# Will this change to a Trainium2 kernel pass its check?

The kernel runs 3 model parts in a row (fnetl, yuan, dsdec) on the 8 cores of one Trainium2 chip. It is written with Tile and Bass and kept as a source tree under src/, which a build step joins into one file. The check builds it, runs it in the instruction-level simulator with the race detector on, and compares the outputs with a reference. The source before the change passes.

## The change

~~~diff
--- a/src/common/plan.py
+++ b/src/common/plan.py
@@ -149,8 +149,8 @@
     "Y2T": ("W8", 0, (128, 8, 24, 2), bf),
     "SG3": ("W9", 0, (128, 6, 24), bf),
     "GT3": ("W2", 0, (128, 2, 6, 24), f32),
-    "FR0": ("B", 0, (128, 8, 192), bf),
-    "FR1": ("B", 3072, (128, 8, 192), bf),
+    "FR0": ("D", 0, (128, 8, 192), bf),
+    "FR1": ("D", 3072, (128, 8, 192), bf),
     "FS0": ("W9", 576, (128, 8, 24), bf),
     "FS1": ("W9", 960, (128, 8, 24), bf),
     "HID3": ("W9", 1344, (128, 6, 24), bf),
--- a/src/dsdec/loads.py
+++ b/src/dsdec/loads.py
@@ -26,6 +26,6 @@
     src = ins["dsdec_w_o"]
     out[4:4] = [Load("WO3", a["WO3"], a["WO3"][:, h, :], src[128 * h : 128 * h + 128, :]) for h in range(2)]
     wd, src = a["WDN"], ins["dsdec_w_down"]
-    out += [Load(f"WD3:{k // 3}", wd, wd[:, k, :], src[128 * k : 128 * k + 128, :]) for k in range(5)]
-    return out + [Load("WD3:1", wd, wd[: HID - 640, 5, :], src[640:HID, :])]
+    out += [Load("WD3", wd, wd[:, k, :], src[128 * k : 128 * k + 128, :]) for k in range(5)]
+    return out + [Load("WD3", wd, wd[: HID - 640, 5, :], src[640:HID, :])]
 
--- a/src/dsdec/stage_attend.py
+++ b/src/dsdec/stage_attend.py
@@ -91,10 +91,13 @@
                 p, lat = prt[:MINE, t, 32 * b : 32 * b + 32], a["LNB"][:MINE, :]
             ins = nc.tensor.matmul(out, p, lat, start=t == 0, stop=t == TILES)
     return pe.tick(ins)
-def run(kit):
+def run(kit, meanwhile):
     nc, a, pe, act, dve = kit.nc, kit.arena, kit.pe, kit.act, kit.dve
     with kit.section("dsdec_attend") as s:
         kit.stream.feed(until="WU3:3", after=(kit.pool, kit.pool.tick(nc.gpsimd.nop())))
+        for part in range(2):
+            kit.pool.tick(nc.gpsimd.memset(a[f"FR{part}"][:], 0.0))
+        s.ends(kit.pool, *a.get("FR0", "FR1"))
         placed = place_queries(kit, (0, 1))
         new_token.latent_row(kit, 5, 6)
         made = new_token.key_column(kit, 7)
@@ -103,16 +106,12 @@
         s.ends(pe, a["GQ"])
         counts = [scores(kit, half) for half in range(2)]
         s.ends(pe, *a.get(*(f"{name}{b}" for name in ("LATT", "ROTT") for b in range(MINE))))
-        pe.hold(nc.gpsimd, counts[1])
-        kit.pool.chain()
-        for part in range(2):
-            kit.pool.tick(nc.gpsimd.memset(a[f"FR{part}"][:], 0.0))
-        s.ends(kit.pool, *a.get("FR0", "FR1"))
         maximum(kit, 0, counts[0])
         turned = new_token.turned(kit, made, 7, 3)
         maximum(kit, 1, counts[1])
         dve.hold(nc.tensor, turned)
         maximum(kit, 2, new_score(kit))
+        meanwhile(s)
         done, fresh, rate = softmax(kit)
         pe.hold(nc.scalar, context(kit, done, fresh))
         dve.hold(nc.scalar)
--- a/src/dsdec/stage_out.py
+++ b/src/dsdec/stage_out.py
@@ -4,7 +4,6 @@
 def run(kit):
     nc, a, pe, act, dve = kit.nc, kit.arena, kit.pe, kit.act, kit.dve
     with kit.section("dsdec_out") as s:
-        kit.stream.feed(until="WD3:0", after=(kit.pool, kit.pool.tick(nc.gpsimd.nop())))
         turned = a.bank(2, 2 * KC * B, dtype=mybir.dt.bfloat16).rearrange("p (h k t) -> p h k t", h=2, k=KC)
         for head in range(2):
             for k in range(KC):
--- a/src/fnetl/stage_ffn.py
+++ b/src/fnetl/stage_ffn.py
@@ -88,7 +88,7 @@
     with kit.section("fnetl_even_up") as s:
         folds = FoldHalves(kit, ("WK", range(KD)))
         up(kit, EVEN, (4, 5, 6, 7), lambda m: folds.steps(2))
-        kit.stream.feed(until="WQ", after=(pe, 3))
+        kit.stream.feed(until="WV", after=(pe, 2))
         nc.scalar.preload_act_table_set(norm.TABLES)
         s.ends_all(pe, act)
         s.last()
--- a/src/schedule.py
+++ b/src/schedule.py
@@ -90,7 +90,7 @@
     stage_queries.run(kit)
     send(scatter_tokens(a["QS"][:], a["GQ"][:]))
     stage_cache.turn(kit, 1, (1, 2, 3, 6, 7))
-    stage_attend.run(kit)
+    stage_attend.run(kit, lambda s: stage_finish.summed(kit, s, 0))
     kit.tc.no_sync_barrier()
     contexts = [scatter_rows(a["CTX"][32 * b : 32 * b + 16, :], a["GC"][8 * b : 8 * b + 8]) for b in range(3)]
     rows = rows_to_root(kit, 1, a["Y1R"][:], lambda rows: rows.rearrange("t (h f) -> (t h) f", h=2))
@@ -98,6 +98,7 @@
     products = [gather(flat(a[f"OS{h}"]), a[f"GO{h}"][:]) for h in range(2)]
     with kit.exchange.over(*(part.dst for part in (*contexts, *products, rows, *sums))):
         send(*contexts)
+        stage_finish.second(kit)
         stage_out.run(kit)
         kit.exchange.start(*products)
         stage_finish.run(kit)
--- a/src/yuan/attend.py
+++ b/src/yuan/attend.py
@@ -83,25 +83,29 @@
         p.raw(j)
     s.ends(pe, *a.get("GZ", "WK", "WQ"))
     p.scale_tables()
-    for j in range(4):
-        p.product(j)
-    folds.steps(KZ)
+    p.product(0)
+    p.product(1)
+    folds.steps(2)
+    p.product(2)
+    folds.steps(2)
+    p.product(3)
     p.turn(0)
     p.turn(1)
     p.turn_leaves(0, act)
     p.turn_leaves(1, act)
     p.rates(4)
     p.turn(2)
+    folds.steps(2)
     p.turn_leaves(2, act)
-    dve.hold(nc.tensor, p.by_block)
-    act.hold(nc.tensor, p.rates_out)
-    dve.hold(nc.tensor, folds.added[-1])
-    p.values(0)
-    p.values_leave(0, act)
+    folds.steps(2)
     act.hold(nc.tensor, p.turned[1][1])
     dve.hold(nc.tensor, p.products[2])
     heads[0].score()
+    dve.hold(nc.tensor, folds.added[-1])
+    act.hold(nc.tensor, p.rates_out)
+    p.values(0)
     heads[0].maxima()
+    p.values_leave(0, act)
     p.turn(3)
     p.turn_leaves(3, dve)
     heads[0].exponentials()
--- a/src/yuan/stage_finish.py
+++ b/src/yuan/stage_finish.py
@@ -2,14 +2,21 @@
 from src.common import fold
 from src.yuan.config import KZ, ROWS
 ADD = mybir.AluOpType.add
+BANKS = (7, 4)
+def summed(kit, s, part):
+    fold.receive(kit, s, f"IN{part}", BANKS[part], first=True)
+def second(kit):
+    with kit.section("yuan_fold") as s:
+        summed(kit, s, 1)
+        s.last()
+        s.ends(kit.pe, kit.arena["CB"])
+        s.ends_all(kit.pe)
 def run(kit):
     nc, a, pe, act, dve = kit.nc, kit.arena, kit.pe, kit.act, kit.dve
     with kit.section("yuan_finish") as s:
-        y, full = a["Y1T"], [fold.receive(kit, s, f"IN{part}", part, first=True) for part in range(2)]
-        kit.stream.feed(until="WD3:1", after=(pe, 2))
+        y = a["Y1T"]
         for part in range(2):
-            bank = a.bank(part, 320).rearrange("p (m t) -> p m t", m=KZ)
-            pe.hold(nc.vector, full[part])
+            bank = a.bank(BANKS[part], 320).rearrange("p (m t) -> p m t", m=KZ)
             n = dve.tick(nc.vector.tensor_tensor(y[:, :, :, part], bank, a["X2"][:, KZ * part : KZ * part + KZ, :], ADD))
         dve.hold(nc.tensor, n)
         rows = a.bank(2, 1024, rows=2 * ROWS, dtype=mybir.dt.bfloat16)
@@ -17,6 +24,7 @@
             both = y[:, j].rearrange("p t h -> p (t h)")
             ins = nc.tensor.transpose(rows[:, 128 * j : 128 * j + 128], both, a["CB"][:, :128])
         pe.hold(nc.scalar, pe.tick(ins))
+        kit.stream.feed(until="WD3", after=(pe, pe.n))
         act.tick(nc.scalar.copy(a["Y1R"][:], rows))
         s.ends(act, a["Y1R"])
         s.last()
~~~

## Review

The change moves FR0 and FR1 from region B to region D and reorders loads, folds and zeroing. Which tiles does the plan place in regions B and D, at which offsets, near the changed lines?

~~~text
$ cat -n src/common/plan.py | sed -n '81,160p'
81	    "WQ": ("B", 0, (128, 16, 256), bf),
82	    "WK": ("B", 8192, (128, 16, 256), bf),
83	    "WV": ("B", 16384, (128, 16, 256), bf),
84	    "WO": ("B", 24576, (128, 2, 2048), bf),
85	    "WDN": ("C", 0, (128, 6, 2048), bf),
86	    "ZR": ("W12", 0, (128, 8, 40), bf),
87	    "LNZ": ("K", 4960, (128, 80), f32),
88	    "RATEZ": ("W9", 0, (128, 8, 40), f32),
89	    "CRS": ("W1", 0, (128, 2, 320), f32),
90	    "GZ": ("C", 2560, (128, 8, 320), bf),
91	    "GZC": ("C", 7680, (128, 8, 320), bf),
92	    "PTT": ("D", 0, (128, 2, 3, 320), bf),
93	    "V": ("D", 3840, (128, 3, 256), bf),
94	    "P": ("D", 5376, (128, 2, 3, 320), bf),
95	    "QK": ("D", 9216, (128, 4, 320), bf),
96	    "AB0": ("D", 11776, (128, 2, 2, 320), bf),
97	    "AB1": ("W6", 0, (128, 2, 2, 320), bf),
98	    "MIX": ("D", 14336, (128, 2, 320), bf),
99	    "X2": ("W1", 0, (128, 16, 40), f32),
100	    "GT": ("W2", 0, (128, 2, 2, 320), bf),
101	    "RATE": ("W7", 0, (128, 8, 40), f32),
102	    "SQ2": ("W2", 2560, (128, 16, 40), bf),
103	    "H2T0": ("W2", 3840, (128, 8, 40), bf),
104	    "H2T1": ("W2", 4480, (128, 8, 40), bf),
105	    "HID": ("W6", 0, (128, 6, 320), bf),
106	    "SG": ("W9", 0, (128, 2, 320), bf),
107	    "Y1T": ("W8", 0, (128, 8, 40, 2), bf),
108	    "Y1R": ("W11", 0, (80, 1024), bf),
109	    "XM": ("W11", 0, (128, 16, 24), bf),
110	    "P240": ("W7", 0, (128, 8, 24), bf),
111	    "P241": ("W7", 384, (128, 8, 24), bf),
112	    "WG3": ("A", 0, (128, 16, 684), bf),
113	    "WU3": ("A", 21888, (128, 16, 684), bf),
114	    "LATT0": ("B", 0, (128, 4, 1024), bf),
115	    "LATT1": ("B", 8192, (128, 4, 1024), bf),
116	    "LATT2": ("B", 16384, (128, 4, 1024), bf),
117	    "ROTT0": ("B", 24576, (128, 1024), bf),
118	    "ROTT1": ("B", 26624, (128, 1024), bf),
119	    "ROTT2": ("B", 28672, (128, 1024), bf),
120	    "WQ3": ("D", 0, (128, 16, 384), bf),
121	    "WKV": ("W14", 0, (128, 16, 72), bf),
122	    "LAT0": ("F", 0, (128, 8, 512), bf),
123	    "LAT1": ("F", 8192, (128, 8, 512), bf),
124	    "LAT2": ("F", 16384, (128, 8, 512), bf),
125	    "ROT0": ("F", 24576, (128, 8, 64), bf),
126	    "ROT1": ("F", 25600, (128, 8, 64), bf),
127	    "ROT2": ("F", 26624, (128, 8, 64), bf),
128	    "WUK": ("H", 0, (128, 4, 256), bf),
129	    "WUV": ("H", 2048, (128, 4, 256), bf),
130	    "WUKT": ("B", 30720, (128, 2, 512), bf),
131	    "WO3": ("H", 4096, (128, 2, 2048), bf),
132	    "GX0": ("W2", 0, (128, 8, 192), bf),
133	    "GX1": ("W2", 3072, (128, 8, 192), bf),
134	    "X3T": ("W12", 0, (128, 16, 24), bf),
135	    "GO0": ("OUT", 0, (128, 8, 192), bf),
136	    "GO1": ("OUT", 3072, (128, 8, 192), bf),
137	    "SQQ": ("W9", 0, (128, 16, 24), bf),
138	    "HQ0": ("W9", 768, (128, 8, 24), bf),
139	    "HQ1": ("W9", 1152, (128, 8, 24), bf),
140	    "X4": ("W1", 0, (128, 16, 24), f32),
141	    "DR": ("W2", 0, (128, 576), f32),
142	    "SQ3": ("W2", 2560, (128, 16, 24), bf),
143	    "H3T": ("W2", 3840, (128, 16, 24), bf),
144	    "PR": ("W6", 0, (128, 1040), bf),
145	    "PRT": ("W6", 2080, (128, 9, 96), bf),
146	    "CTX": ("W6", 3808, (128, 512), bf),
147	    "OS0": ("W7", 0, (128, 8, 24), bf),
148	    "OS1": ("W7", 384, (128, 8, 24), bf),
149	    "Y2T": ("W8", 0, (128, 8, 24, 2), bf),
150	    "SG3": ("W9", 0, (128, 6, 24), bf),
151	    "GT3": ("W2", 0, (128, 2, 6, 24), f32),
152	    "FR0": ("B", 0, (128, 8, 192), bf),
153	    "FR1": ("B", 3072, (128, 8, 192), bf),
154	    "FS0": ("W9", 576, (128, 8, 24), bf),
155	    "FS1": ("W9", 960, (128, 8, 24), bf),
156	    "HID3": ("W9", 1344, (128, 6, 24), bf),
157	    "Y2R0": ("W11", 0, (48, 512), bf),
158	    "Y2R1": ("W11", 2048, (48, 512), bf),
159	    "QS": ("OUT", 0, (24, 1224), bf),
160	    "GQ": ("OUT", 2464, (24, 1224), bf),
~~~

Lines 152 and 153 of src/common/plan.py put FR0 and FR1 at B 0 and 3072, over LATT0; in D the same 6144 bytes lie under WQ3 (D 0), and schedule.py line 90 runs stage_queries before attend. Which banks does attend use?

~~~text
$ cat -n src/dsdec/stage_attend.py | sed -n '1,80p'
1	from concourse import mybir
2	from src.common.constants import BLOCKS
3	from src.dsdec import new_token
4	from src.dsdec.config import B, HEAD_ROW, KC, MINE, TILES
5	ACTF, ALU, AX, BF = mybir.ActivationFunctionType, mybir.AluOpType, mybir.AxisListType, mybir.dt.bfloat16
6	ROWS = 96
7	def place_queries(kit, banks):
8	    nc, a, pe, act, dve = kit.nc, kit.arena, kit.pe, kit.act, kit.dve
9	    out = []
10	    for head in range(2):
11	        turned = a.bank(banks[head], (KC + 1) * B, dtype=BF).rearrange("p (k t) -> p k t", t=B)
12	        for k in range(KC + 1):
13	            rows = 128 if k < KC else 64
14	            first = HEAD_ROW * head + 128 * k
15	            ins = nc.tensor.transpose(turned[:rows, k, :], a["GQ"][:, first : first + rows], a["CB"][:B, :B])
16	        line, engine = (act, nc.scalar) if head else (dve, nc.vector)
17	        copy = nc.scalar.copy if head else nc.vector.tensor_copy
18	        pe.hold(engine, pe.tick(ins))
19	        place = a["QP"][:, :, :, 0:16].rearrange("p k b (r h) -> p k b r h", h=2)[:, :, :, :, head]
20	        copy(place[:, 0:KC], turned[:, 0:KC, :].rearrange("p k (b r) -> p k b r", b=MINE))
21	        last = copy(place[:64, KC], turned[:64, KC, :].rearrange("p (b r) -> p b r", b=MINE))
22	        out.append((line, line.tick(last)))
23	    return out
24	def scores(kit, half):
25	    nc, a = kit.nc, kit.arena
26	    cols = slice(512 * half, 512 * half + 512)
27	    for k in range(KC + 1):
28	        for b in range(MINE):
29	            q, keys = (a["QP"][:, k, b, :], a[f"LATT{b}"][:, k, cols]) if k < KC else (a["QP"][:64, k, b, :], a[f"ROTT{b}"][:64, cols])
30	            out = a.bank(half, 512)[32 * b : 32 * b + 32, :]
31	            ins = nc.tensor.matmul(out, q, keys, start=k == 0, stop=k == KC)
32	    return kit.pe.tick(ins)
33	def new_score(kit):
34	    nc, a, pe = kit.nc, kit.arena, kit.pe
35	    for k in range(KC + 1):
36	        for b in range(MINE):
37	            rows = 128 if k < KC else 64
38	            out = a.bank(2, 1)[32 * b : 32 * b + 32, :]
39	            ins = nc.tensor.matmul(out, a["QP"][:rows, k, b, :], a["LNT"][:rows, k, b : b + 1], start=k == 0, stop=k == KC)
40	    return pe.tick(ins)
41	def maximum(kit, i, count):
42	    kit.pe.hold(kit.nc.vector, count)
43	    bank = kit.arena.bank(i, 512 if i < 2 else 1, rows=ROWS)
44	    kit.dve.tick(kit.nc.vector.tensor_reduce(kit.arena["STAT"][:ROWS, 16 + i : 17 + i], bank, AX.X, ALU.max))
45	def softmax(kit):
46	    nc, a, pe, act, dve = kit.nc, kit.arena, kit.pe, kit.act, kit.dve
47	    stat = a["STAT"]
48	    top, total = stat[:ROWS, 16:19], stat[:ROWS, 24:27]
49	    low, whole, rate = (stat[:ROWS, 32 + j : 33 + j] for j in range(3))
50	    banks = [a.bank(0, 512, rows=ROWS), a.bank(1, 512, rows=ROWS), a.bank(2, 1, rows=ROWS)]
51	    dve.chain()
52	    dve.hold(nc.scalar, dve.tick(nc.vector.tensor_reduce(low, top, AX.X, ALU.max, negate=True)))
53	    done = []
54	    for i, bank in enumerate(banks):
55	        cols = slice(512 * i, 512 * i + 512) if i < 2 else slice(1024, 1025)
56	        ins = nc.scalar.activation(a["PR"][:ROWS, cols], bank, ACTF.Exp, bias=low, accum_out=total[:, i : i + 1])
57	        done.append(act.tick(ins))
58	    act.hold(nc.vector, done[2])
59	    dve.tick(nc.vector.tensor_reduce(whole, total, AX.X, ALU.add))
60	    dve.chain()
61	    dve.tick(nc.vector.reciprocal(rate, whole))
62	    fresh = dve.tick(nc.vector.tensor_scalar_mul(a["PD"][:ROWS, :], a["CB"][:ROWS, BLOCKS : BLOCKS + 3], a["PR"][:ROWS, 1024:1025]))
63	    return done, fresh, rate
64	def context(kit, done, fresh):
65	    nc, a, pe, act, dve = kit.nc, kit.arena, kit.pe, kit.act, kit.dve
66	    ident, prt = a["CB"], a["PRT"]
67	    moved = []
68	    for half in range(2):
69	        act.hold(nc.tensor, done[half])
70	        turned = a.bank(3 + half, 4 * ROWS, dtype=BF)
71	        for t in range(4):
72	            at = 128 * (4 * half + t)
73	            ins = nc.tensor.transpose(turned[:, ROWS * t : ROWS * t + ROWS], a["PR"][:ROWS, at : at + 128], ident[:ROWS, :ROWS])
74	        line, engine = (act, nc.scalar) if half else (dve, nc.vector)
75	        copy = nc.scalar.copy if half else nc.vector.tensor_copy
76	        pe.hold(engine, pe.tick(ins))
77	        moved.append((line, line.tick(copy(prt[:, 4 * half : 4 * half + 4, :].rearrange("p t r -> p (t r)"), turned))))
78	    dve.hold(nc.tensor, fresh)
79	    last = a.bank(5, ROWS, rows=MINE, dtype=BF)
80	    pe.hold(nc.vector, pe.tick(nc.tensor.transpose(last, a["PD"][:ROWS, :], ident[:ROWS, :ROWS])))
~~~

Which files define the section, its ends, hold and tick?

~~~text
$ grep -rnE 'def |^class ' src/common
src/common/evacuate.py:2:def by_receiver(kit, s, blocks, banks, product, *, per_part, tokens, part=0, made=0, after_pair=None, after_part=None):
src/common/norm.py:4:def over(ap, blocks):
src/common/norm.py:6:def along(ap, tokens):
src/common/norm.py:8:def column_sum(kit, total, src, *, first=True, last=True):
src/common/norm.py:13:def inverse_rms(kit, total, tokens, width, rows=128, place=None):
src/common/norm.py:20:def centered(kit, full, banks, sums, gain, *, tokens, width=1024, places=("VB", "VS", "CV", "SQ"), rates=None, meanwhile=None):
src/common/norm.py:24:    def out(line, copy, to, h):
src/common/section.py:1:class Section:
src/common/section.py:2:    def __init__(self, kit, name):
src/common/section.py:5:    def __enter__(self):
src/common/section.py:13:    def ends(self, line, *tensors):
src/common/section.py:15:    def ends_all(self, *lines):
src/common/section.py:18:    def at(self, sem, value, tensors):
src/common/section.py:20:    def last(self):
src/common/section.py:26:    def __exit__(self, *exc):
src/common/kit.py:6:class Kit:
src/common/kit.py:7:    def __init__(self, tc, ins, outs):
src/common/kit.py:19:    def section(self, name):
src/common/arena.py:5:class Arena:
src/common/arena.py:6:    def __init__(self, nc):
src/common/arena.py:18:    def __getitem__(self, name):
src/common/arena.py:28:    def get(self, *names):
src/common/arena.py:30:    def bank(self, i, cols, *, rows=128, at=0, dtype=mybir.dt.float32):
src/common/lines.py:1:class Line:
src/common/lines.py:2:    def __init__(self, tc, engine, name):
src/common/lines.py:6:    def tick(self, instruction):
src/common/lines.py:10:    def hold(self, engine, count=None):
src/common/lines.py:12:    def chain(self):
src/common/stream.py:5:def kilobytes(load):
src/common/stream.py:7:class Stream:
src/common/stream.py:8:    def __init__(self, tc):
src/common/stream.py:17:    def enter(self, section):
src/common/stream.py:19:    def plan(self, *lists):
src/common/stream.py:22:    def feed(self, size=None, *, until=None, after=None):
src/common/stream.py:31:    def aside(self, engine, loads, lane):
src/common/stream.py:37:    def start(self, load):
src/common/stream.py:47:    def close(self):
src/common/stream.py:54:    def hold(self, engine, *keys):
src/common/constants.py:16:def tables():
src/common/constants.py:27:def own_masks(kit, row):
(71 lines in all)
~~~

The stage order has the queries before attend, and WQ3 sits under the new place of FR0 and FR1. Where does the queries stage read WQ3, and with which engine and section end?

~~~text
$ cat -n src/dsdec/stage_queries.py | sed -n '1,80p'
1	from concourse import mybir
2	from src.common import norm
3	from src.common.constants import vec
4	from src.dsdec.config import B, D, DOWN, HEAD_ROW, KD, LATENT, SCALE
5	ACTF, MULT = mybir.ActivationFunctionType, mybir.AluOpType.mult
6	HALF = KD // 2
7	HEADS = ((0, 128), (192, 128), (128, 64), (320, 64))
8	class Queries:
9	    def __init__(self, kit):
10	        self.kit, a = kit, kit.arena
11	        self.heads = a.bank(2, len(HEADS) * B).rearrange("p (j t) -> p j t", j=len(HEADS))
12	        self.down, self.total, self.rows = a.bank(3, DOWN, rows=B), a.bank(7, B), a.bank(6, 1, rows=B)
13	    def enter(self, s, part):
14	        kit, nc, a, pe, act, dve = self.kit, self.kit.nc, self.kit.arena, self.kit.pe, self.kit.act, self.kit.dve
15	        m, total = slice(HALF * part, HALF * part + HALF), a.bank(part, HALF * B)
16	        for r in range(8):
17	            ins = nc.tensor.matmul(total, a["CB"][:, :128], a[f"GX{part}"][:, r, :], start=r == 0, stop=r == 7)
18	        pe.hold(nc.vector, pe.tick(ins))
19	        s.ends(pe, a[f"GX{part}"])
20	        x, gain = total.rearrange("p (m t) -> p m t", m=HALF), norm.along(vec(kit, "dsdec_g_a", m.start, HALF), B)
21	        self.scaled = dve.tick(nc.vector.tensor_tensor(a[f"HQ{part}"][:], x, gain, MULT))
22	        dve.hold(nc.scalar, self.scaled)
23	        self.squared = act.tick(nc.scalar.activation(a["SQQ"][:, m, :], x, ACTF.Square))
24	        act.tick(nc.scalar.copy(a["X3T"][:, m, :], x))
25	    def products(self, part, *js):
26	        nc, a = self.kit.nc, self.kit.arena
27	        for j in js:
28	            first, count = HEADS[j]
29	            for k in range(HALF):
30	                w = a["WQ3"][:, HALF * part + k, first : first + count]
31	                ins = nc.tensor.matmul(
32	                    self.heads[:count, j, :], w, a[f"HQ{part}"][:, k, :],
33	                    start=part == j == k == 0, stop=part == 1 and k == HALF - 1, skip_group_check=True,
34	                )
35	        return ins
36	    def columns(self, part):
37	        nc, a = self.kit.nc, self.kit.arena
38	        for k in range(HALF):
39	            w = a["WKV"][:, HALF * part + k, :]
40	            ins = nc.tensor.matmul(self.down, a[f"HQ{part}"][:, k, :], w, start=part == k == 0, stop=part == 1 and k == HALF - 1)
41	        return ins
42	    def sums(self, part):
43	        nc, a = self.kit.nc, self.kit.arena
44	        squares = a["SQQ"][:, HALF * part : HALF * part + HALF, :]
45	        self.kit.act.hold(nc.tensor, self.squared)
46	        ins = norm.column_sum(self.kit, self.total, squares, first=part == 0, last=part == 1)
47	        known = self.kit.pe.tick(ins)
48	        for k in range(HALF):
49	            ins = nc.tensor.matmul(self.rows, squares[:, k, :], a["ONES_B"][:, 0:1], start=part == k == 0, stop=part == 1 and k == HALF - 1)
50	        return known, self.kit.pe.tick(ins)
51	def first(kit):
52	    a, pe, act, dve = kit.arena, kit.pe, kit.act, kit.dve
53	    with kit.section("dsdec_enter") as s:
54	        q = Queries(kit)
55	        q.enter(s, 0)
56	        dve.hold(kit.nc.tensor, q.scaled)
57	        q.products(0, 0, 1, 2, 3)
58	        q.columns(0)
59	        q.sums(0)
60	        s.last()
61	        s.ends(pe, *a.get("CB", "WQ3", "WKV", "HQ0", "SQQ", "ONES_B"))
62	        s.ends(act, *a.get("SQQ", "X3T"))
63	        s.ends(dve, *a.get("HQ0", "VECB"))
64	        s.ends_all(pe, act, dve)
65	def run(kit):
66	    nc, a, pe, act, dve = kit.nc, kit.arena, kit.pe, kit.act, kit.dve
67	    with kit.section("dsdec_queries") as s:
68	        q = Queries(kit)
69	        q.enter(s, 1)
70	        dve.hold(nc.tensor, q.scaled)
71	        q.products(1, 0)
72	        summed, summed_rows = q.sums(1)
73	        full = pe.tick(q.products(1, 1, 2, 3))
74	        pe.hold(nc.scalar, summed)
75	        known, rate = norm.inverse_rms(kit, q.total, B, D)
76	        pe.hold(nc.scalar, summed_rows)
77	        log, rate_rows = a["STAT"][:B, 52:53], a["STAT"][:B, 53:54]
78	        act.tick(nc.scalar.activation(log, q.rows, ACTF.Ln, bias=a["EPS"][:B], scale=1.0 / D))
79	        act.chain()
80	        act.tick(nc.scalar.activation(rate_rows, log, ACTF.Exp, scale=-0.5))
~~~

stage_queries.py lines 30 and 31 read WQ3 on the tensor engine. The attend file's lines 10 to 39 and 43 show banks 0 to 2 used, 3 to 5 in context at 70 and 79. The rest of the stage was not shown. Which banks does context finish in, and what surrounds the place where the change puts meanwhile?

~~~text
$ cat -n src/dsdec/stage_attend.py | sed -n '80,140p'
80	    pe.hold(nc.vector, pe.tick(nc.tensor.transpose(last, a["PD"][:ROWS, :], ident[:ROWS, :ROWS])))
81	    moved.append((dve, dve.tick(nc.vector.tensor_copy(prt[:MINE, TILES, :], last))))
82	    for t in range(TILES + 1):
83	        if t % 4 == 0:
84	            line, count = moved[t // 4]
85	            line.hold(nc.tensor, count)
86	        for b in range(MINE):
87	            out = a.bank(6, 512)[32 * b : 32 * b + 32, :]
88	            if t < TILES:
89	                p, lat = prt[:, t, 32 * b : 32 * b + 32], a[f"LAT{b}"][:, t, :]
90	            else:
91	                p, lat = prt[:MINE, t, 32 * b : 32 * b + 32], a["LNB"][:MINE, :]
92	            ins = nc.tensor.matmul(out, p, lat, start=t == 0, stop=t == TILES)
93	    return pe.tick(ins)
94	def run(kit):
95	    nc, a, pe, act, dve = kit.nc, kit.arena, kit.pe, kit.act, kit.dve
96	    with kit.section("dsdec_attend") as s:
97	        kit.stream.feed(until="WU3:3", after=(kit.pool, kit.pool.tick(nc.gpsimd.nop())))
98	        placed = place_queries(kit, (0, 1))
99	        new_token.latent_row(kit, 5, 6)
100	        made = new_token.key_column(kit, 7)
101	        for line, count in placed:
102	            line.hold(nc.tensor, count)
103	        s.ends(pe, a["GQ"])
104	        counts = [scores(kit, half) for half in range(2)]
105	        s.ends(pe, *a.get(*(f"{name}{b}" for name in ("LATT", "ROTT") for b in range(MINE))))
106	        pe.hold(nc.gpsimd, counts[1])
107	        kit.pool.chain()
108	        for part in range(2):
109	            kit.pool.tick(nc.gpsimd.memset(a[f"FR{part}"][:], 0.0))
110	        s.ends(kit.pool, *a.get("FR0", "FR1"))
111	        maximum(kit, 0, counts[0])
112	        turned = new_token.turned(kit, made, 7, 3)
113	        maximum(kit, 1, counts[1])
114	        dve.hold(nc.tensor, turned)
115	        maximum(kit, 2, new_score(kit))
116	        done, fresh, rate = softmax(kit)
117	        pe.hold(nc.scalar, context(kit, done, fresh))
118	        dve.hold(nc.scalar)
119	        act.tick(nc.scalar.mul(a["CTX"][:ROWS, :], a.bank(6, 512, rows=ROWS), rate))
120	        s.ends(act, a["CTX"])
121	        s.last()
122	        s.ends(pe, *a.get("QP", "CB", "LNB", "M3", "KT", "LNT", "PR", "PD", "PRT", "LAT0", "LAT1", "LAT2"))
123	        s.ends(act, *a.get("QP", "DR", "STAT", "EPS", "PR", "PRT"))
124	        s.ends(dve, *a.get("QP", "KT", "LNB", "GCR", "LNT", "STAT", "PR", "PD", "PRT", "CB"))
125	        s.ends_all(pe, act, dve)
~~~

The listing of src/common placed Section in src/common/section.py, from line 1. How does a section state when tensors are free?

~~~text
$ cat -n src/common/section.py | sed -n '1,40p'
1	class Section:
2	    def __init__(self, kit, name):
3	        self.kit, self.done = kit, {}
4	        self.guard = kit.tc.tile_critical(name=name, done=self.done)
5	    def __enter__(self):
6	        for line in self.kit.lines:
7	            line.n = 0
8	        self.kit.arena.touched.clear()
9	        self.kit.arena.used.clear()
10	        self.kit.stream.enter(self)
11	        self.guard.__enter__()
12	        return self
13	    def ends(self, line, *tensors):
14	        self.at(line.sem, line.n, tensors)
15	    def ends_all(self, *lines):
16	        for line in lines:
17	            self.ends(line, *(self.kit.arena.banks[i] for i in sorted(self.kit.arena.touched)))
18	    def at(self, sem, value, tensors):
19	        self.done.setdefault((sem, value), []).extend(t[:] for t in tensors)
20	    def last(self):
21	        for line in self.kit.lines:
22	            if line.n:
23	                line.chain()
24	                line.tick(line.engine.nop())
25	                self.at(line.sem, line.n, ())
26	    def __exit__(self, *exc):
27	        self.kit.stream.close()
28	        listed = {t.name for tensors in self.done.values() for t in tensors}
29	        missing = {name for name in self.kit.arena.used if self.kit.arena.placed[name].name not in listed}
30	        assert exc[0] or not missing, f"done= leaves out {sorted(missing)}: the section would drain"
31	        for line in self.kit.lines:
32	            assert exc[0] or not line.n or (line.sem, line.n) in self.done, "last() is missing"
33	        return self.guard.__exit__(*exc)
~~~

The change calls fold.receive from src/yuan/stage_finish.py with banks 7 and 4, bank 7 inside the attend section. The listing of src/common was cut before the rest of the files, such as fold. What does the fold file contain, line by line?

~~~text
$ grep -rnE . src/common/fold.py
1:from concourse import mybir
2:def part_view(kit, part, blocks):
3:    return kit.arena[f"OUT{part}"][:].rearrange("p s (m t) -> p s m t", m=blocks)
4:def start(kit, bank, residual):
5:    identity = kit.arena["CB"][:, :128] if residual.dtype == mybir.dt.bfloat16 else kit.arena["IDF"][:]
6:    return kit.nc.tensor.matmul(kit.arena.bank(bank, residual.free_size()), identity, residual, start=True, stop=False)
7:def receive(kit, s, place, bank, *, first=False, cols=slice(0, 320), last=True):
8:    nc, a, got = kit.nc, kit.arena, kit.arena[place]
9:    for r in range(8):
10:        out = a.bank(bank, cols.stop - cols.start)
11:        ins = nc.tensor.matmul(out, a["CB"][:, :128], got[:, r, cols], start=first and r == 0, stop=r == 7)
12:    count = kit.pe.tick(ins)
13:    if last:
14:        s.ends(kit.pe, got)
15:    return count
~~~

The change shows the vector engine in stage_finish.py reading the banks that fold.receive line 11 writes. stage_attend.py in dsdec passes banks 5, 6, 7 and 3 to new_token at lines 99, 100 and 112, and the change writes bank 7 after maximum of new_score. Which engine reads bank 7 last in new_token, and which counts does it return?

~~~text
$ grep -rnE . src/dsdec/new_token.py
1:from concourse import mybir
2:from src.common.layout import cols
3:from src.dsdec.config import B, DOWN, HEAD_ROW, KC, LATENT, MINE
4:ACTF, ALU, BF = mybir.ActivationFunctionType, mybir.AluOpType, mybir.dt.bfloat16
5:FIRST = 7 * DOWN
6:def latent_row(kit, first_bank, rest_bank):
7:    nc, a, pe, act, dve = kit.nc, kit.arena, kit.pe, kit.act, kit.dve
8:    down = a["GQ"][:, 2 * HEAD_ROW :]
9:    first, rest = a.bank(first_bank, FIRST, rows=MINE), a.bank(rest_bank, DOWN, rows=MINE)
10:    for r in range(8):
11:        out = first[:, DOWN * r : DOWN * r + DOWN] if r < 7 else rest
12:        ins = nc.tensor.matmul(out, a["CB"][:B, r:B:8], down, start=True, stop=True)
13:    pe.hold(nc.scalar, pe.tick(ins))
14:    total, log, rate = a["STAT"][:MINE, 48:50], a["STAT"][:MINE, 50:51], a["STAT"][:MINE, 51:52]
15:    pieces = ((slice(0, FIRST), first), (slice(FIRST, LATENT), rest[:, : LATENT - FIRST]))
16:    for j, (at, piece) in enumerate(pieces):
17:        act.tick(nc.scalar.activation(a["DR"][:MINE, at], piece, ACTF.Square, accum_out=total[:, j : j + 1]))
18:    act.hold(nc.vector)
19:    dve.hold(nc.scalar, dve.tick(nc.vector.tensor_reduce(rate, total, mybir.AxisListType.X, ALU.add)))
20:    act.tick(nc.scalar.activation(log, rate, ACTF.Ln, bias=a["EPS"][:MINE], scale=1.0 / LATENT))
21:    act.chain()
22:    act.hold(nc.vector, act.tick(nc.scalar.activation(rate, log, ACTF.Exp, scale=-0.5)))
23:    for at, piece in pieces:
24:        ins = nc.vector.scalar_tensor_tensor(a["LNB"][:MINE, at], piece, rate, a["GCR"][:, at], ALU.mult, ALU.mult)
25:    return dve.tick(ins)
26:def key_column(kit, bank):
27:    nc, a, pe, dve = kit.nc, kit.arena, kit.pe, kit.dve
28:    out = a.bank(bank, B, rows=64, dtype=BF)
29:    key = a["GQ"][:, 2 * HEAD_ROW + DOWN - 64 :]
30:    pe.hold(nc.vector, pe.tick(nc.tensor.transpose(out, key, a["CB"][:B, :B])))
31:    return dve.tick(nc.vector.tensor_copy(a["KT"][:64, :], out[:, 7:B:8]))
32:def turned(kit, made, turned_bank, key_bank):
33:    nc, a, pe, dve = kit.nc, kit.arena, kit.pe, kit.dve
34:    dve.hold(nc.tensor, made)
35:    out = a.bank(turned_bank, 4 * KC, dtype=BF)
36:    for k in range(KC):
37:        nc.tensor.transpose(out[:, 4 * k : 4 * k + 3], a["LNB"][:MINE, cols(k)], a["CB"][:MINE, :MINE])
38:    key = a.bank(key_bank, MINE, rows=64)
39:    ins = nc.tensor.matmul(key, a["M3"][:64, 0:64], a["KT"][:64, :], start=True, stop=True)
40:    pe.hold(nc.vector, pe.tick(ins))
(42 lines in all)
~~~

The sum in bank 7 must outlive attend and the sum in bank 4 must outlive stage_out, since schedule.py lines 101 to 103 run stage_out before the finish. Which banks does stage_out use, and what does it tick on the pool engine?

~~~text
$ grep -rnE . src/dsdec/stage_out.py
1:from concourse import mybir
2:from src.common.layout import cols
3:from src.dsdec.config import B, KC, KD
4:def run(kit):
5:    nc, a, pe, act, dve = kit.nc, kit.arena, kit.pe, kit.act, kit.dve
6:    with kit.section("dsdec_out") as s:
7:        kit.stream.feed(until="WD3:0", after=(kit.pool, kit.pool.tick(nc.gpsimd.nop())))
8:        turned = a.bank(2, 2 * KC * B, dtype=mybir.dt.bfloat16).rearrange("p (h k t) -> p h k t", h=2, k=KC)
9:        for head in range(2):
10:            for k in range(KC):
11:                ins = nc.tensor.transpose(turned[:, head, k, :], a["GC"][:, head, cols(k)], a["CB"][:B, :B])
12:        pe.hold(nc.vector, pe.tick(ins))
13:        dve.hold(nc.tensor, dve.tick(nc.vector.tensor_copy(a["GCT"][:], turned)))
14:        mixed = a.bank(0, 2 * B).rearrange("p (h t) -> p h t", h=2)
15:        for head in range(2):
16:            for k in range(KC):
17:                latents = a["GCT"][:, head, k, :].rearrange("p (b r) -> p r b", b=3)
18:                w = a["WUV"][:, k, 128 * head : 128 * head + 128]
19:                ins = nc.tensor.matmul(mixed[:, head, :], w, latents, start=k == 0, stop=k == KC - 1)
20:        pe.hold(nc.vector, pe.tick(ins))
21:        dve.hold(nc.tensor, dve.tick(nc.vector.tensor_copy(a["MX3"][:], mixed)))
22:        for half in range(2):
23:            out = a.bank((1, 3)[half], KD // 2 * B).rearrange("p (m t) -> p m t", m=KD // 2)
24:            for m in range(KD // 2):
25:                for head in range(2):
26:                    w = a["WO3"][:, head, cols(KD // 2 * half + m)]
27:                    ins = nc.tensor.matmul(out[:, m, :], w, a["MX3"][:, head, :], start=head == 0, stop=head == 1)
28:            line, copy = (dve, nc.vector.tensor_copy) if half else (act, nc.scalar.copy)
29:            pe.hold(line.engine, pe.tick(ins))
30:            line.tick(copy(a[f"OS{half}"][:], out))
31:            s.ends(line, a[f"OS{half}"])
32:        s.last()
33:        s.ends(pe, *a.get("CB", "GC", "GCT", "WUV", "WO3", "MX3"))
34:        s.ends(dve, *a.get("GCT", "MX3"))
35:        s.ends_all(pe, act, dve)
~~~

stage_out uses banks 2, 0, 1 and 3 (lines 8, 14, 23), so banks 7 and 4 are not rewritten on those lines. Sections come from tile_critical in src/common/section.py line 4, which is given done=. Which docs lines describe tile_critical and its done argument?

~~~text
$ grep -rnE 'tile_critical|_critical' docs
(library or docs, not printed)
~~~

How does done= order sections, entry waits and semaphore counts?

~~~text
$ cat -n docs/trainium-docs/programming-models/02-tile.md | sed -n '118,160p'
(library or docs, not printed)
~~~

Still open: with the WD3:0 feed gone from stage_out, does src/dsdec/loads.py put anything, such as WO3, after WU3:3, and what ends new_token.turned at lines 41 and 42?

~~~text
$ grep -rnE '^def (first|rest|sequence|keys|paired|load)\(|WO3|WU3|WG3|WUV|"LNT"|paired|out\[4|zip\(gate|zip\(|return \[load|return out|layout\.load|key = f|range\(0, ' src/dsdec
src/dsdec/stage_out.py:18:                w = a["WUV"][:, k, 128 * head : 128 * head + 128]
src/dsdec/stage_out.py:26:                    w = a["WO3"][:, head, cols(KD // 2 * half + m)]
src/dsdec/stage_out.py:33:        s.ends(pe, *a.get("CB", "GC", "GCT", "WUV", "WO3", "MX3"))
src/dsdec/stage_cache.py:43:        turn_tiles(kit, range(7), jobs + sequence_jobs(kit, b), until="WU3:1")
src/dsdec/stage_ffn.py:26:            outs = (gates[m // 3][:count, m % 3, :], "WG3"), (ups[m // 3][at : at + count, m % 3, :], "WU3")
src/dsdec/stage_ffn.py:33:                for m_, x in zip(halves, x4):
src/dsdec/stage_ffn.py:40:                for m_, x in zip(halves, x4):
src/dsdec/stage_ffn.py:79:        s.ends(pe, *a.get("X3T", "GO0", "GO1", "CB", "SQ3", "ONES_B", "WG3", "WU3", "HID3", "WDN"))
src/dsdec/stage_attend.py:23:    return out
src/dsdec/stage_attend.py:39:            ins = nc.tensor.matmul(out, a["QP"][:rows, k, b, :], a["LNT"][:rows, k, b : b + 1], start=k == 0, stop=k == KC)
src/dsdec/stage_attend.py:97:        kit.stream.feed(until="WU3:3", after=(kit.pool, kit.pool.tick(nc.gpsimd.nop())))
src/dsdec/stage_attend.py:122:        s.ends(pe, *a.get("QP", "CB", "LNB", "M3", "KT", "LNT", "PR", "PD", "PRT", "LAT0", "LAT1", "LAT2"))
src/dsdec/stage_attend.py:124:        s.ends(dve, *a.get("QP", "KT", "LNB", "GCR", "LNT", "STAT", "PR", "PD", "PRT", "CB"))
src/dsdec/loads.py:4:def sequence(kit, b):
src/dsdec/loads.py:8:    return out + [Load(f"LAT{b}", a[f"LAT{b}"], a[f"LAT{b}"][:, t : t + 4], whole[:, t : t + 4]) for t in (0, 4)]
src/dsdec/loads.py:13:    return out
src/dsdec/loads.py:16:def keys(kit):
src/dsdec/loads.py:17:    return layout.load(kit, "WKV", "dsdec_w_kv")
src/dsdec/loads.py:18:def first(kit):
src/dsdec/loads.py:21:    out += layout.load(kit, "WQ3", "dsdec_w_q")
src/dsdec/loads.py:22:    return out + [latent(kit, "WUV", "dsdec_w_uv"), Load("GCR", a["GCR"], a["GCR"][:, :], ins["dsdec_g_c"][:].unsqueeze(0).to_broadcast([3, 512]))]
src/dsdec/loads.py:23:def rest(kit):
src/dsdec/loads.py:25:    out = layout.paired(layout.load(kit, "WG3", "dsdec_w_gate", 4), layout.load(kit, "WU3", "dsdec_w_up", 4))
src/dsdec/loads.py:27:    out[4:4] = [Load("WO3", a["WO3"], a["WO3"][:, h, :], src[128 * h : 128 * h + 128, :]) for h in range(2)]
src/dsdec/loads.py:30:    return out + [Load("WD3:1", wd, wd[: HID - 640, 5, :], src[640:HID, :])]
src/dsdec/stage_queries.py:51:def first(kit):
src/dsdec/new_token.py:41:    nc.vector.tensor_copy(a["LNT"][:, 0:KC, :], out.rearrange("p (k b) -> p k b", b=4)[:, :, 0:3])
src/dsdec/new_token.py:42:    return dve.tick(nc.vector.tensor_copy(a["LNT"][:64, KC, :], key))
~~~

The last lines answer both: WO3 sits at index 4 of loads.py line 27, likely ahead of WU3:3, and new_token.py line 42 ticks after line 41 read bank 7. Layout's paired was not read, so that point stays likely. What does the check print for the changed kernel?

## Verdict

1. FR0 and FR1 move from under LATT0 to D 0 to 6144, under WQ3. The hold on counts[1] guarded LATT0. WQ3's readers are in the queries sections (stage_queries.py lines 30, 61); the section rules in 02-tile.md order the aliased memset after them.
2. IN0 is summed into bank 7 inside attend. The tensor engine waits for turned (new_token.py lines 41 and 42), which ends the reads of bank 7. Context uses banks 3 to 6, stage_out 0 to 3. IN1 goes into bank 4 in a section of its own. The vector reads in yuan_finish lie across a section edge, so bank tracking replaces the hold.
3. WD3 is fed after count 1 of yuan_finish. WO3 stands at index 4, likely ahead of WU3:3, so stage_out needs no feed of its own.
4. The heaviest risk is a lost wait on bank 7 or WQ3; both are ordered.

Forecast: passes.

## The check

~~~text
tile_stack_fnetl_yuan_dsdec.py: 39 modules, 2106 lines
Relative error of output 0 in the simulator: 3.311e-03
Relative error of output 1 in the simulator: 6.543e-03
Relative error of output 2 in the simulator: 7.509e-03
1 passed
~~~

## What the pass rests on

The check passed with relative errors of 3.311e-03, 6.543e-03 and 7.509e-03. The safety of the early IN0 sum rests most on the vector engine having left bank 7, which the hold on turned shows. If the sum is placed ahead of that hold, does the race detector report bank 7?

In dsdec_attend, new_token.turned transposes LNB into bank 7 on the tensor engine, and line 41 of new_token.py copies that bank into LNT on the vector engine. The hold on turned makes the tensor engine wait for that copy; inside a section Tile adds no wait between instructions. With the IN0 sum moved ahead of this hold, its matrix products overwrite bank 7 while nothing orders them after the copy. The new score still waits, so just the bank's guard is gone. The race detector should report a data race on bank 7.

~~~diff
--- a/src/dsdec/stage_attend.py
+++ b/src/dsdec/stage_attend.py
@@ -109,9 +109,9 @@
         maximum(kit, 0, counts[0])
         turned = new_token.turned(kit, made, 7, 3)
         maximum(kit, 1, counts[1])
+        meanwhile(s)
         dve.hold(nc.tensor, turned)
         maximum(kit, 2, new_score(kit))
-        meanwhile(s)
         done, fresh, rate = softmax(kit)
         pe.hold(nc.scalar, context(kit, done, fresh))
         dve.hold(nc.scalar)
~~~

The build likely succeeds and the run likely stops with a RaceCondition on bank 7, between a tensor-engine matrix product of the IN0 sum and the vector engine's copy of turned in new_token.py line 41.

~~~text
tile_stack_fnetl_yuan_dsdec.py: 39 modules, 2106 lines
E   concourse.bass_interp.WorkerRaceCondition: Worker process crashed during simulation: 1 (exit code 1), 2 (exit code 1), 3 (exit code 1), 4 (exit code 1), 5 (exit code 1), 6 (exit code 1), 7 (exit code 1), 8 (exit code 1)
E   Worker 1 raised bass_rust.PsumBankConflict: PSUM bank conflict (core 0): DVE READ(bank7) and the earlier PE WRITE(bank7) both use PSUM bank 7, partitions 0-31, and nothing orders them: the earlier instruction is PE instruction #1161 and engine DVE is only synchronized with PE instructions through #1160. Two engines may not access one 2048-byte PSUM bank within the same 32-partition quadrant at the same time, reads included and whether or not their bytes overlap (here partitions 0-127 on PE and 0-127 on DVE): the bank is one single-ported RAM per partition and the hardware does not arbitrate. On trn2 the NEFF runs to completion and NRT reports TRAINIUM_NC_ERROR_TYPE_PSUM_COLLISION (NRT_EXEC_COMPLETED_WITH_ERR, code 1004), a colliding read can return corrupted data and a colliding Activation or DVE write is mostly dropped; measured for every pairing of a PE write, an Activation read or write and a DVE read or write in one block, clean across quadrants and across banks. Order the two with a semaphore wait, or put them on different banks. (neuron-cc's scheduler fences such pairs, in 
E   Prior Instruction I-2985 :  PE Matmult wait:S[collective_6_88]>=32 out=[dt.float32@bank7_set:[[512, 128], [1, 320]]] in=[dt.bfloat16@timed_kernel/IN0_706_set:[[2560, 128], [1, 320]], dt.bfloat16@timed_kernel/CB_162_set:[[444, 128], [1, 128]]] start_tensor_calc=True stop_tensor_calc=False tile_size=(128, 128) tile_position=(0, 0)  layer=timed_kernel
E   Current Instruction I-2981 : DVE TensorCopy wait:S[line_pe]>=171 out=[dt.bfloat16@timed_kernel/LNT_2980_set:[[15, 128], [1, 12]]] in=[dt.bfloat16@bank7_set:[[1024, 128], [4, 4], [1, 3]]]  layer=timed_kernel
E   Prior WRITE AP: PhysicalAccessPattern(ap=[[512, 128], [1, 320]], offset=0, dtype=dt.float32, dynamic_ap_info=None, memref='bank7', memsetref='bank7_set', shape_register=None, bass_ap=None)
E   Current READ AP: PhysicalAccessPattern(ap=[[1024, 128], [4, 4], [1, 3]], offset=0, dtype=dt.bfloat16, dynamic_ap_info=None, memref='bank7', memsetref='bank7_set', shape_register=None, bass_ap=None)
E   Prior Instruction Traceback:
E     File "test_sim_stack_fnetl_yuan_dsdec.py", line 1161, in test_tile_stack_fnetl_yuan_dsdec
E       _rtest()
E     File "test_sim_stack_fnetl_yuan_dsdec.py", line 867, in test_tile_stack_fnetl_yuan_dsdec
E       _ret = tile_stack_fnetl_yuan_dsdec_kernel(tc, ins, outs)
E     File "src/main.py:5, in tile_stack_fnetl_yuan_dsdec_kernel
E       schedule__run(tc, ins, outs)
E     File "src/schedule.py:28, in schedule__run
E       schedule__dsdec(kit)
E     File "src/schedule.py:93, in schedule__dsdec
E       dsdec_stage_attend__run(kit, lambda s: yuan_stage_finish__summed(kit, s, 0))
E     File "src/dsdec/stage_attend.py:112, in dsdec_stage_attend__run
E       meanwhile(s)
E     File "src/schedule.py:93, in <lambda>
E       dsdec_stage_attend__run(kit, lambda s: yuan_stage_finish__summed(kit, s, 0))
E     File "src/yuan/stage_finish.py:7, in yuan_stage_finish__summed
E       common_fold__receive(kit, s, f"IN{part}", yuan_stage_finish__BANKS[part], first=True)
E     File "src/common/fold.py:11, in common_fold__receive
E       ins = nc.tensor.matmul(out, a["CB"][:, :128], got[:, r, cols], start=first and r == 0, stop=r == 7)
E   Current Instruction Traceback:
E     File "test_sim_stack_fnetl_yuan_dsdec.py", line 1161, in test_tile_stack_fnetl_yuan_dsdec
E       _rtest()
E     File "test_sim_stack_fnetl_yuan_dsdec.py", line 867, in test_tile_stack_fnetl_yuan_dsdec
E       _ret = tile_stack_fnetl_yuan_dsdec_kernel(tc, ins, outs)
E     File "src/main.py:5, in tile_stack_fnetl_yuan_dsdec_kernel
E       schedule__run(tc, ins, outs)
E     File "src/schedule.py:28, in schedule__run
E       schedule__dsdec(kit)
E     File "src/schedule.py:93, in schedule__dsdec
E       dsdec_stage_attend__run(kit, lambda s: yuan_stage_finish__summed(kit, s, 0))
E     File "src/dsdec/stage_attend.py:110, in dsdec_stage_attend__run
E       turned = dsdec_new_token__turned(kit, made, 7, 3)
E     File "src/dsdec/new_token.py:41, in dsdec_new_token__turned
E       nc.vector.tensor_copy(a["LNT"][:, 0:dsdec_config__KC, :], out.rearrange("p (k b) -> p k b", b=4)[:, :, 0:3])
E   (The other workers' errors are in this exception's `raised`, and on stderr.)
1 failed
~~~

## Why

In src/dsdec/stage_attend.py, new_token.turned puts transposes into bank 7, and the vector engine copies them into LNT (new_token.py, line 41). The hold dve.hold(nc.tensor, turned) makes the tensor engine wait for the tick on line 42, behind that copy. The changed kernel sums IN0 into bank 7 after this hold, and it passed. With the sum moved ahead of the hold, worker 1 raised PsumBankConflict between the sum's first Matmult and the LNT copy, with nothing ordering the two. The runs do not isolate the moves of FR0 and FR1, the WV and WD3 feeds, the IN1 sum in bank 4 or the reordered yuan attend. In these runs, the version that wrote bank 7 between the call of turned and the hold on it failed, and the versions with no such write there passed.

Read before the verdict: src/common/plan.py:81-160, src/dsdec/stage_attend.py:1-80, src/dsdec/stage_queries.py:1-80, src/dsdec/stage_attend.py:80-140, src/common/section.py:1-40, docs/trainium-docs/programming-models/02-tile.md:118-160.
